# Will this change to a Trainium2 kernel pass its check?

The kernel runs 3 model parts in a row (vith, stable3, phimoe) on the 8 cores of one Trainium2 chip. It is written with Tile and Bass and kept as a source tree under src/, which a build step joins into one file. The check builds it, runs it in the instruction-level simulator with the race detector on, and compares the outputs with a reference. The source before the change passes.

## The change

~~~diff
--- a/src/phimoe/experts.py
+++ b/src/phimoe/experts.py
@@ -46,7 +46,7 @@
     T = k.t
     for u in range(2):
         lo = c * 1024 + u * 512
-        yield slot[:, u, :], T.back[:, i * 128 : i * 128 + 128], T.yx2[:, lo : lo + 512], True, True
+        yield slot[:, u, :], T.back2[:, i * 128 : i * 128 + 128], T.yx2[:, lo : lo + 512], True, True
 def landed(k, last):
     for n in range(N[last] - 3, N[last] + 1):
         k.pe.wait_ge(k.s.ld[n % 16], 16 * (n // 16 + 1))
--- a/src/phimoe/finish.py
+++ b/src/phimoe/finish.py
@@ -14,7 +14,6 @@
     if i == 0:
         pe.wait_ge(s.r_b, 2 * GAIN)
         pe.wait_ge(s.r_m, GAIN)
-        dve.wait_ge(s.r_res, GAIN)
     pe.wait_ge(s.d_free, max(d - 1, 0))
     for r in range(8):
         op = pe.matmul(out, (T.backs0, T.backs1)[i][:, r, :], T.inbox4[:, r, :], start=r == 0, stop=r == 7)
--- a/src/phimoe/further.py
+++ b/src/phimoe/further.py
@@ -9,7 +9,7 @@
     k.dve.tensor_scalar(T.route[:, 8:], T.route[:, 8:], float(SLOTS), None, OP.add)
     route.seat(k)
     route.flip_back(k, pd[1])
-    k.dve.tensor_copy(T.back[:], route.flipped(pd[1]))
+    k.dve.tensor_copy(T.back2[:], route.flipped(pd[1]))
     for q in range(4):
         eng, slot = ((k.act, pa[q // 2]), (k.dve, pd[q // 2]))[q % 2]
         multiply(k, experts.gather_pieces(k, slot, q))
--- a/src/phimoe/plan.py
+++ b/src/phimoe/plan.py
@@ -35,6 +35,7 @@
     "part4": (143360, (128, 2, 2048), BF, 8, 9),
     "yx2": (151552, (128, 2048), BF, 8, 9),
     "extra": (155648, (128, 2, 256), BF, 8, 9),
+    "back2": (156672, (128, 256), BF, 8, 9),
 }
 EARLY = ["g_p", "b_p", "gates", "gates_all"]
 FIRST = [f"gate{x}{i}" for i in range(PIECES - 1) for x in range(2)]
--- a/src/phimoe/route.py
+++ b/src/phimoe/route.py
@@ -25,10 +25,11 @@
         pe.matmul(ps[:, 72:88], T.one_all[:], T.chosen_all[:, i], start=i == 0, stop=i == 1)
     pe.matmul(ps[:, 8:72], T.one_all[:], T.upper[:, :64], start=True, stop=True).then_inc(s.d_full, 1)
     dve.wait_ge(s.d_full, d + 1)
-    dve.tensor_copy(T.route[:, :4], ps[:, :4])
-    dve.tensor_reduce(T.count[:], ps[:, 72:88], AX.X, OP.max).then_inc(s.gate, 1)
+    dve.tensor_scalar(T.route[:, :4], ps[:, :4], 50.0, None, OP.add)
+    dve.tensor_reduce(T.route[:, 4:5], ps[:, 72:88], AX.X, OP.max)
     dve.tensor_copy(T.route[:, 8:], ps[:, 8:72]).then_inc(s.d_free, 1)
     dve.wait_ge(s.d_free, d + 1)
+    dve.tensor_scalar(T.count[:], T.route[:, 4:5], 50.0, None, OP.add).then_inc(s.gate, 1)
     seat(k).then_inc(s.gate, 1)
     return d + 1
 def seat(k):
--- a/src/schedule.py
+++ b/src/schedule.py
@@ -19,7 +19,7 @@
     tc, nc, s, outs, counted, gathered, every = k.tc, k.nc, k.s, k.outs, k.t.count, k.t.y1g, (k.t.every20, k.t.every21)
     y0 = nc.dram_tensor("y0_all", [768, 1280], BF, addr_space="Shared")
     y1 = nc.dram_tensor("y1_first", [256, 2560], BF, addr_space="Shared")
-    done = {(s.r_y00, PAIR_GAIN): [y0[:, :]], (s.r_y01, PAIR_GAIN): [y0[:, :]], (s.r_y10, PAIR_GAIN): [y1[:, :]], (s.r_y11, GAIN): [gathered[:]]}
+    done = {(s.r_y00, PAIR_GAIN): [y0[:, :]], (s.r_y01, PAIR_GAIN): [y0[:, :]], (s.r_y10, PAIR_GAIN): [y1[:, :]], (s.r_y11, GAIN): [gathered[:]], (s.r_res, GAIN): [k.t.res[:]]}
     with tc.tile_critical(name="main", done=done):
         a, d = vith.front(k)
         a, d = vith.attention(k, a, d)
~~~

## Review

No result has been printed yet. The diff moves the write of back in further.py and its read in experts.py to back2, edits the count path in route.py and moves the s.r_res wait into done. What does plan.py place around byte 156672, and how long does each neighbour live?

~~~text
$ cat -n src/phimoe/plan.py | sed -n '1,75p'
1	from concourse import mybir
2	from src.common.types import BF, F32
3	from src.phimoe.config import PIECES
4	TENSORS = {
5	    "gates": (8352, (128, 2, 2), BF, 0, 8),
6	    "gates_all": (8896, (128, 2, 16), BF, 0, 8),
7	    "chosen_all": (8960, (128, 2, 16), BF, 4, 8),
8	    "gates_f": (11808, (128, 4), F32, 4, 8),
9	    "chosen": (11840, (128, 4), F32, 4, 8),
10	    "chosen_b": (11872, (128, 4), BF, 4, 8),
11	    "count": (11904, (128, 1), mybir.dt.int32, 4, 8),
12	    "route": (11936, (128, 72), F32, 4, 8),
13	    "pick": (12224, (128, 2, 128), BF, 4, 8),
14	    "pick_g": (12736, (128, 2, 128), BF, 4, 8),
15	    "back": (13248, (128, 256), BF, 4, 8),
16	    "w_gate": (75776, (128, 14, 896), BF, 3, 8),
17	    "w_gate_b": (100864, (128, 2, 896), BF, 4, 8),
18	    "w_upm": (104448, (128, 16, 896), BF, 4, 8),
19	    "w_dn_b": (62720, (128, 3, 2048), BF, 7, 8),
20	    "w_dn_a": (31744, (128, 4, 2048), BF, 8, 8),
21	    "h": (58624, (64, 2048), BF, 7, 7),
22	    "hall": (190336, (128, 2, 2048), BF, 7, 8),
23	    "hid_rows": (4768, (128, 512), BF, 8, 8),
24	    "sg": (48128, (128, 448), F32, 8, 8),
25	    "hid4": (29696, (128, 4, 128), BF, 8, 8),
26	    "hxT": (25600, (128, 16, 128), BF, 8, 8),
27	    "yx": (165376, (128, 2048), BF, 9, 9),
28	    "backs0": (50944, (128, 8, 128), BF, 6, 9),
29	    "backs1": (162816, (128, 8, 128), BF, 6, 9),
30	    "inbox4": (200576, (128, 8, 256), BF, 8, 9),
31	    "res": (198528, (128, 2, 256), BF, 7, 9),
32	    "y2": (199552, (128, 2, 256), BF, 8, 9),
33	    "every20": (75776, (128, 8, 256), BF, 9, 9),
34	    "every21": (79872, (128, 8, 256), BF, 9, 9),
35	    "part4": (143360, (128, 2, 2048), BF, 8, 9),
36	    "yx2": (151552, (128, 2048), BF, 8, 9),
37	    "extra": (155648, (128, 2, 256), BF, 8, 9),
38	}
39	EARLY = ["g_p", "b_p", "gates", "gates_all"]
40	FIRST = [f"gate{x}{i}" for i in range(PIECES - 1) for x in range(2)]
41	MIDDLE = [f"gate{x}{PIECES - 1}" for x in range(2)] + [f"up{x}{i}" for i in range(2) for x in range(2)]
42	MIDDLE_B = [f"up{x}{i}" for i in range(2, PIECES) for x in range(2)]
43	LATE_B = [f"dn1{j}" for j in range(3)]
44	LATE_A = [f"dn0{j}" for j in range(3)] + ["dn03", "dn13"]
~~~

Lines 15 and 37 place back at 13248, and extra at 155648 with 2*256*2 = 1024 bytes, so extra ends at 156672, where back2 starts; back2 runs 512 bytes to 157184. The phimoe table alone does not show what other tables put in 156672 to 157184. How does schedule.py order the phases, and what does the done map cover at the end of the critical section?

~~~text
$ cat -n src/schedule.py | sed -n '1,75p'
1	from src.common.exchange import GAIN, PAIR_GAIN, SENT
2	from src.common.sections import finished
3	from src.common.types import BF
4	from src.phimoe import further
5	from src.phimoe import order as phimoe
6	from src.stable3 import order as stable3
7	from src.vith import order as vith
8	def settle(k):
9	    s, pool = k.s, k.pool
10	    vith_sends = (s.t_mix, 1), (s.t_h2, 6), (s.t_n, 2), (s.t_p0, 2), (s.t_p1, 2), (s.t_p2, 2)
11	    other_sends = (s.t_q0, 4), (s.t_q1, 4), (s.t_h, 1), (s.t_m, 1), (s.t_y, 7), (s.t_cr, 3), (s.hello, 1)
12	    for sem, n in vith_sends + other_sends:
13	        pool.wait_ge(sem, SENT * n)
14	def store(k, out, src):
15	    k.nc.sync.dma_start(out=out, in_=src, cond=k.pid == 0)
16	def store_rows(k, out, rows):
17	    store(k, out.rearrange("(a b) n -> b a n", b=16), rows[:, :].rearrange("(a b) n -> b a n", b=16))
18	def run(k):
19	    tc, nc, s, outs, counted, gathered, every = k.tc, k.nc, k.s, k.outs, k.t.count, k.t.y1g, (k.t.every20, k.t.every21)
20	    y0 = nc.dram_tensor("y0_all", [768, 1280], BF, addr_space="Shared")
21	    y1 = nc.dram_tensor("y1_first", [256, 2560], BF, addr_space="Shared")
22	    done = {(s.r_y00, PAIR_GAIN): [y0[:, :]], (s.r_y01, PAIR_GAIN): [y0[:, :]], (s.r_y10, PAIR_GAIN): [y1[:, :]], (s.r_y11, GAIN): [gathered[:]]}
23	    with tc.tile_critical(name="main", done=done):
24	        a, d = vith.front(k)
25	        a, d = vith.attention(k, a, d)
26	        a, d = vith.owner(k, a, d)
27	        a, d = vith.mlp_groups(k, a, d)
28	        a, d = stable3.first(k, a, d, y0)
29	        a, d = stable3.second(k, a, d, y1)
30	        k.sp.wait_ge(s.r_h, GAIN)
31	        a, d = phimoe.first_pass(k, a, d)
32	        settle(k)
33	        done |= finished(k, "main", a, d)
34	    (count,) = nc.values_load_multi_w_load_instructions(
35	        counted[0:1, 0:1], min_val=0, max_val=256, skip_runtime_bounds_check_because="a count of 256 tokens", bass_reorder=False
36	    )[1]
37	    store_rows(k, outs[0], y0)
38	    store_rows(k, outs[1][:256, :], y1)
39	    further.passes(k, count)
40	    store(k, outs[1][256:, :].rearrange("(i q) n -> q i n", i=2), gathered[:])
41	    done = {(s.r_y20, GAIN): [every[0][:]], (s.r_y21, GAIN): [every[1][:]]}
42	    with tc.tile_critical(name="phimoe_down", done=done):
43	        a, d = phimoe.output(k, 0, 0)
44	        k.pool.wait_ge(s.t_y, 9 * SENT)
45	        done |= finished(k, "phimoe_down", a, d)
46	    for i in range(2):
47	        store(k, outs[2][128 * i : 128 * i + 128, :], every[i][:].rearrange("p r n -> p (r n)"))
48	    k.close.close()
~~~

The edits in route.py change the writer of count and add 50.0 to columns 0 to 3. What are the old and surrounding lines of route.py, and how is route used after seat?

~~~text
$ cat -n src/phimoe/route.py | sed -n '1,75p'
1	from src.common.exchange import push
2	from src.common.stream import N
3	from src.common.types import AX, BF, OP
4	from src.phimoe.config import SLOTS
5	def choose(k, after_d):
6	    s, T, dve = k.s, k.t, k.dve
7	    for n in (N["gates"], N["gates_all"]):
8	        dve.wait_ge(s.ld[n % 16], 16 * (n // 16 + 1))
9	    dve.wait_ge(s.d_free, after_d)
10	    dve.tensor_scalar(T.chosen_all[:], T.gates_all[:], 0.0, None, OP.not_equal)
11	    dve.tensor_copy(T.gates_f[:], T.gates[:].rearrange("p i x -> p (i x)")).then_inc(s.gate, 1)
12	    dve.wait_ge(s.gate, 1)
13	    dve.tensor_scalar(T.chosen[:], T.gates_f[:], 0.0, None, OP.not_equal)
14	    dve.tensor_scalar(T.chosen_b[:], T.gates_f[:], 0.0, None, OP.not_equal).then_inc(s.gate, 1)
15	def places(k, d):
16	    s, T, pe, dve = k.s, k.t, k.pe, k.dve
17	    ps = k.pd[d % 2][:, 0]
18	    pe.wait_ge(s.gate, 2)
19	    pe.wait_ge(s.d_free, max(d - 1, 0))
20	    first, second = T.chosen_b[:, :2], T.chosen_b[:, 2:]
21	    pe.matmul(ps[:, 0:2], T.upper[:], first, start=True, stop=True)
22	    pe.matmul(ps[:, 2:4], T.upper[:], second, start=True, stop=False)
23	    pe.matmul(ps[:, 2:4], T.one_all[:], first, start=False, stop=True)
24	    for i in range(2):
25	        pe.matmul(ps[:, 72:88], T.one_all[:], T.chosen_all[:, i], start=i == 0, stop=i == 1)
26	    pe.matmul(ps[:, 8:72], T.one_all[:], T.upper[:, :64], start=True, stop=True).then_inc(s.d_full, 1)
27	    dve.wait_ge(s.d_full, d + 1)
28	    dve.tensor_copy(T.route[:, :4], ps[:, :4])
29	    dve.tensor_reduce(T.count[:], ps[:, 72:88], AX.X, OP.max).then_inc(s.gate, 1)
30	    dve.tensor_copy(T.route[:, 8:], ps[:, 8:72]).then_inc(s.d_free, 1)
31	    dve.wait_ge(s.d_free, d + 1)
32	    seat(k).then_inc(s.gate, 1)
33	    return d + 1
34	def seat(k):
35	    T, dve = k.t, k.dve
36	    row = T.route[:, 8:]
37	    for i in range(2):
38	        for x in range(2):
39	            c = slice(2 * i + x, 2 * i + x + 1)
40	            cols = slice(x * SLOTS, x * SLOTS + SLOTS)
41	            dve.tensor_scalar(T.pick[:, i, cols], row, T.route[:, c], T.chosen[:, c], OP.is_equal, OP.mult)
42	            op = dve.tensor_scalar(T.pick_g[:, i, cols], row, T.route[:, c], T.gates_f[:, c], OP.is_equal, OP.mult)
43	    return op
44	def first_pass(k, d):
45	    s, T, pe, dve = k.s, k.t, k.pe, k.dve
46	    pe.wait_ge(s.gate, 4)
47	    pe.wait_ge(s.d_free, max(d - 1, 0))
48	    flip_back(k, k.pd[d % 2]).then_inc(s.d_full, 1)
49	    dve.wait_ge(s.d_full, d + 1)
50	    dve.tensor_copy(T.back[:], flipped(k.pd[d % 2])).then_inc(s.d_free, 1)
51	    return d + 1
52	def send(k):
53	    T = k.t
54	    for i, backs in enumerate((T.backs0, T.backs1)):
55	        push(k, backs[:], T.back[:, i * 128 : i * 128 + 128], k.s.r_b, k.s.t_y, repeat="R p n -> S p R n")
56	def flipped(slot):
57	    return slot[:, 0, :128].bitcast(BF)
58	def flip_back(k, slot):
59	    out = flipped(slot).rearrange("p (i t) -> p i t", i=2)
60	    for i in range(2):
61	        op = k.pe.transpose(out[:, i, :], k.t.pick_g[:, i, :], k.t.eye[:])
62	    return op
~~~

The diff makes further.py write back2 in place of back. What surrounds this write, and what is ordered against it on the PE?

~~~text
$ cat -n src/phimoe/further.py | sed -n '1,70p'
1	import concourse.bass as bass
2	from concourse.kernels.custom_comms import collective
3	from src.common.softmax import multiply
4	from src.common.types import ALL, BF, FN, OP
5	from src.phimoe import experts, route
6	from src.phimoe.config import PASSES, SLOTS, UNITS
7	def one(k):
8	    T, pa, pd = k.t, k.pa, k.pd
9	    k.dve.tensor_scalar(T.route[:, 8:], T.route[:, 8:], float(SLOTS), None, OP.add)
10	    route.seat(k)
11	    route.flip_back(k, pd[1])
12	    k.dve.tensor_copy(T.back[:], route.flipped(pd[1]))
13	    for q in range(4):
14	        eng, slot = ((k.act, pa[q // 2]), (k.dve, pd[q // 2]))[q % 2]
15	        multiply(k, experts.gather_pieces(k, slot, q))
16	        experts.gathered(k, eng, slot, q)
17	    multiply(k, experts.unit_pieces(k, pa[1], "gate"))
18	    multiply(k, experts.unit_pieces(k, pd[1], "up"))
19	    k.act.activation(T.sg[:], pa[1][:, 0, :UNITS], FN.Silu)
20	    k.dve.tensor_tensor(T.hid_rows[:, :UNITS], T.sg[:], pd[1][:, 0, :UNITS], OP.mult)
21	    experts.flip_units(k, pa[0])
22	    experts.flipped_units(k, k.act.copy, pa[0])
23	    for c, slot in enumerate((pa[0], pd[0], pa[1], pd[1])):
24	        multiply(k, experts.down_pieces(k, slot, c))
25	        k.dve.tensor_copy(T.yx2[:, c * 512 : c * 512 + 512], slot[:, 0, :])
26	    for i in range(2):
27	        for c, slot in enumerate((pa[1], pd[1])):
28	            multiply(k, experts.back_pieces(k, slot, i, c))
29	            sums = T.part4[:, i, c * 1024 : c * 1024 + 1024].rearrange("p (u n) -> p u n", u=2)
30	            k.dve.tensor_tensor(sums, slot[:], sums, OP.add)
31	def add(k):
32	    nc, T = k.nc, k.t
33	    part, total = (nc.dram_tensor(n, [256, 2048], BF) for n in ("further_part", "further_total"))
34	    nc.sync.dma_start(out=part.rearrange("(i p) n -> p i n", i=2), in_=T.part4[:])
35	    collective(k.tc, "AllReduce", OP.add, ALL, ins=[part[:, :]], outs=[total[:, :]])
36	    nc.sync.dma_start(out=T.extra[:], in_=total.rearrange("(i p) n -> p i n", i=2)[:, :, bass.ds(k.pid * 256, 256)])
37	    k.dve.tensor_tensor(T.res[:], T.res[:], T.extra[:], OP.add)
38	def passes(k, count, n=1):
39	    with k.tc.If(count > n * SLOTS, preferred_fallthrough_block=False):
40	        if n == 1:
41	            k.dve.memset(k.t.part4[:], 0.0)
42	        one(k)
43	        if n < PASSES - 1:
44	            passes(k, count, n + 1)
45	        if n == 1:
46	            add(k)
~~~

Line 37 of further.py reads and writes res on the DVE. Lines 9 to 12 of further.py use route and back. How does arena.py turn the phase pair of back2 into an allocation?

~~~text
$ cat -n src/common/arena.py | sed -n '1,26p'
1	from concourse import mybir
2	from src.common.consts import TENSORS as CONSTS
3	from src.phimoe.plan import TENSORS as PHIMOE
4	from src.stable3.plan import TENSORS as STABLE3
5	from src.vith.plan import TENSORS as VITH
6	BASE, END = 16640, 229344
7	TABLE = {**CONSTS, **VITH, **STABLE3, **PHIMOE}
8	def size(shape, dtype):
9	    n = mybir.dt.size(dtype)
10	    for d in shape[1:]:
11	        n *= d
12	    return n
13	def check_plan():
14	    rows = [(o, o + size(sh, dt), a, b, n) for n, (o, sh, dt, a, b) in TABLE.items()]
15	    for i, (lo, hi, a, b, n) in enumerate(rows):
16	        assert lo % 32 == 0 and BASE + hi <= END, (n, lo, hi)
17	        for lo2, hi2, a2, b2, m in rows[:i]:
18	            assert hi <= lo2 or hi2 <= lo or b < a2 or b2 < a, f"{n} {lo}-{hi} phases {a}-{b} and {m} {lo2}-{hi2} phases {a2}-{b2}"
19	def place(k):
20	    check_plan()
21	    nc = k.nc
22	    k.close.enter_context(nc.sbuf_tensor("arena", [128, END - BASE], mybir.dt.uint8))
23	    k.t = type("Tensors", (), {})()
24	    for name, (offset, shape, dtype, _, _) in TABLE.items():
25	        setattr(k.t, name, nc.alloc_sbuf_tensor_at(name, list(shape), dtype, offset=BASE + offset))
26	    k.pa, k.pd = ([nc.alloc_psum_tensor(f"{r}{i}", [128, 2, 512], mybir.dt.float32) for i in range(2)] for r in ("pa", "pd"))
~~~

The hazards to check are a changed pass count from the 50.0 offset, the bytes of back2, the new order of r_res and the gate count. What are SLOTS and PASSES, and where is each used over src/?

~~~text
$ grep -rnE 'SLOTS|PASSES|s\.gate\b|r_res|T\.count|t\.count|\.route\b|GAIN =|SENT =|T\.res|t\.res|\.back2|T\.back\b' src
src/schedule.py:19:    tc, nc, s, outs, counted, gathered, every = k.tc, k.nc, k.s, k.outs, k.t.count, k.t.y1g, (k.t.every20, k.t.every21)
src/common/exchange.py:2:GAIN = 16
src/common/exchange.py:3:PAIR_GAIN = 32
src/common/exchange.py:4:SENT = 16
src/common/sems.py:15:    "r_n1", "r_n2", "r_h", "r_b", "r_res",
src/phimoe/experts.py:49:        yield slot[:, u, :], T.back[:, i * 128 : i * 128 + 128], T.yx2[:, lo : lo + 512], True, True
src/phimoe/config.py:2:SLOTS = 64
src/phimoe/config.py:3:PASSES = 4
src/phimoe/route.py:4:from src.phimoe.config import SLOTS
src/phimoe/route.py:11:    dve.tensor_copy(T.gates_f[:], T.gates[:].rearrange("p i x -> p (i x)")).then_inc(s.gate, 1)
src/phimoe/route.py:12:    dve.wait_ge(s.gate, 1)
src/phimoe/route.py:14:    dve.tensor_scalar(T.chosen_b[:], T.gates_f[:], 0.0, None, OP.not_equal).then_inc(s.gate, 1)
src/phimoe/route.py:18:    pe.wait_ge(s.gate, 2)
src/phimoe/route.py:28:    dve.tensor_copy(T.route[:, :4], ps[:, :4])
src/phimoe/route.py:29:    dve.tensor_reduce(T.count[:], ps[:, 72:88], AX.X, OP.max).then_inc(s.gate, 1)
src/phimoe/route.py:30:    dve.tensor_copy(T.route[:, 8:], ps[:, 8:72]).then_inc(s.d_free, 1)
src/phimoe/route.py:32:    seat(k).then_inc(s.gate, 1)
src/phimoe/route.py:36:    row = T.route[:, 8:]
src/phimoe/route.py:40:            cols = slice(x * SLOTS, x * SLOTS + SLOTS)
src/phimoe/route.py:41:            dve.tensor_scalar(T.pick[:, i, cols], row, T.route[:, c], T.chosen[:, c], OP.is_equal, OP.mult)
src/phimoe/route.py:42:            op = dve.tensor_scalar(T.pick_g[:, i, cols], row, T.route[:, c], T.gates_f[:, c], OP.is_equal, OP.mult)
src/phimoe/route.py:46:    pe.wait_ge(s.gate, 4)
src/phimoe/route.py:50:    dve.tensor_copy(T.back[:], flipped(k.pd[d % 2])).then_inc(s.d_free, 1)
src/phimoe/route.py:55:        push(k, backs[:], T.back[:, i * 128 : i * 128 + 128], k.s.r_b, k.s.t_y, repeat="R p n -> S p R n")
src/phimoe/further.py:6:from src.phimoe.config import PASSES, SLOTS, UNITS
src/phimoe/further.py:9:    k.dve.tensor_scalar(T.route[:, 8:], T.route[:, 8:], float(SLOTS), None, OP.add)
src/phimoe/further.py:12:    k.dve.tensor_copy(T.back[:], route.flipped(pd[1]))
src/phimoe/further.py:37:    k.dve.tensor_tensor(T.res[:], T.res[:], T.extra[:], OP.add)
src/phimoe/further.py:39:    with k.tc.If(count > n * SLOTS, preferred_fallthrough_block=False):
src/phimoe/further.py:43:        if n < PASSES - 1:
src/phimoe/finish.py:6:    push(k, k.t.res[:], k.t.y1[ROWS, :2048], k.s.r_res, k.s.t_y, rearrange="R (i p) (S n) -> S (R p) i n", sizes={"i": 2, "S": 8})
src/phimoe/finish.py:17:        dve.wait_ge(s.r_res, GAIN)
src/phimoe/finish.py:23:    dve.tensor_tensor(T.y2[:, i], out, T.res[:, i], OP.add).then_inc(s.d_free, 1)
~~~

Line 23 of finish.py reads res on the DVE. The bytes 156672 to 157184 must be compared with the other tables. Which of the tiles of stable3 lie over 156672 to 157184, and until which phase?

~~~text
$ cat -n src/stable3/plan.py | sed -n '1,33p'
1	from src.common.types import BF, F32
2	TENSORS = {
3	    "row3": (9856, (1, 2, 480), BF, 2, 7),
4	    "acc3": (11776, (1, 2, 480), F32, 2, 3),
5	    "cs": (15616, (128, 4, 20), BF, 0, 7),
6	    "sn": (15776, (128, 4, 20), BF, 0, 7),
7	    "angles": (15936, (128, 2, 4, 10), BF, 0, 7),
8	    "raw3": (101376, (128, 3, 2, 10, 320), BF, 0, 3),
9	    "w3": (31744, (128, 10, 3, 320), BF, 2, 7),
10	    "tmp3": (195456, (128, 2, 960), F32, 2, 3),
11	    "alln": (190336, (128, 2, 8, 10, 32), BF, 4, 6),
12	    "hn": (200576, (128, 10, 512), BF, 4, 7),
13	    "w_o3": (16384, (128, 3, 2560), BF, 5, 7),
14	    "P3a0": (53504, (128, 2, 384), BF, 5, 7),
15	    "P3a1": (55040, (128, 2, 384), BF, 5, 7),
16	    "P3b0": (56576, (128, 2, 512), BF, 5, 7),
17	    "P3b1": (186496, (128, 2, 512), BF, 6, 7),
18	    "qkT3": (133120, (128, 8, 512), BF, 5, 7),
19	    "qk3": (141312, (128, 4, 8, 128), BF, 5, 7),
20	    "v3": (149504, (128, 4, 4, 81), BF, 5, 7),
21	    "part3": (152576, (128, 2, 2560), BF, 6, 7),
22	    "y1": (178816, (96, 2560), BF, 7, 9),
23	    "y1b": (20480, (96, 2560), BF, 8, 8),
24	    "y1g": (133120, (128, 2, 2560), BF, 8, 9),
25	    "mix3": (4768, (128, 4, 384), BF, 4, 7),
26	    "inbox3": (165376, (128, 2, 2560), BF, 5, 8),
27	    "mT3": (175616, (128, 2, 3, 128), BF, 5, 7),
28	    "rot": (210816, (128, 2, 8, 20), F32, 5, 7),
29	    "turn": (2848, (128, 2, 8, 20), F32, 5, 7),
30	}
31	SMALL = ["g_s", "b_s", "cos", "sin"]
32	EARLY = ["q0", "q1", "k0", "k1", "v0", "v1"]
33	LATE = ["w_o30", "w_o31", "w_o32"]
~~~

Arena check in arena.py lines 17 to 18 passes for back2 against part3 (152576 + 10240 = 162816, phases 6 to 7) and y1g (133120 + 10240 = 143360). PASSES is 4 and SLOTS 64, with SLOTS*PASSES = 256. The If in line 39 of further.py and the load in line 34 of schedule.py depend on Tile. Which pages of docs/ describe done, tile_critical and If?

~~~text
$ grep -rnE 'tile_critical|done=|tc\.If|values_load' docs
(library or docs, not printed)
~~~

docs/SKILL.md line 168 and programming-models/02-tile.md lines 118 to 160 were pointed to for sections with done. What do those lines say about keys, the tiles listed, and waits after a section?

~~~text
$ cat -n docs/trainium-docs/programming-models/02-tile.md | sed -n '84,163p'
(library or docs, not printed)
~~~

Which waits stand around send_input and route.send in stable3/order.py?

~~~text
$ cat -n src/stable3/order.py | sed -n '40,106p'
40	    d = scored = scores(k, t, a, d, cols)
41	    a, d = also("scores", a, d)
42	    a = qkv.project(k, "v", u, a)
43	    if t == 2:
44	        phimoe_load.late(k, a)
45	    qkv.rotate(k, u, rows)
46	    d = lifted = attend.lift_tile(k, t, d, scored)
47	    a = weighed = weights(k, t, a, lifted)
48	    a = cols = qkv.columns(k, u, a)
49	    a, d = also("weights", a, d)
50	    d = mixed = attend.values(k, t, d, weighed)
51	    d = scored = scores(k, u, a, d, cols)
52	    a = flipped = out_proj.flip_mix(k, t, a, mixed)
53	    a, d = also("mix", a, d)
54	    a, d = chunk(k, t, 0, a, d, flipped)
55	    d = lifted = attend.lift_tile(k, u, d, scored)
56	    a, d = chunk(k, t, 1, a, d, flipped)
57	    if t == 0:
58	        k.act.wait_ge(k.s.t_p0, 2 * SENT)
59	    a = weighed = weights(k, u, a, lifted)
60	    for c in (2, 3):
61	        a, d = chunk(k, t, c, a, d, flipped)
62	    d = mixed = attend.values(k, u, d, weighed)
63	    a, d = also("values", a, d)
64	    a = flipped = out_proj.flip_mix(k, u, a, mixed)
65	    for c in range(4):
66	        a, d = chunk(k, u, c, a, d, flipped)
67	        if t == 0 and c == 1:
68	            qkv.order_tokens(k, 1)
69	    return a, d
70	def first(k, a, d, y0):
71	    held = a
72	    def tokens(a, d):
73	        return a, vith_finish.flip_group(k, 8, 1, d)
74	    def down(i):
75	        def part(a, d):
76	            a, d = mlp.down(k, 2, i, a, d, held)
77	            mlp.send(k, 2, i, a, d)
78	            return a, d
79	        return part
80	    def last(a, d):
81	        d = fold(k, 2, d)
82	        phimoe_load.late_b(k, d)
83	        return a, d
84	    a, d = pair(k, 0, a, d, v=tokens, weights=down(0), mix=down(1), values=last)
85	    for u, n in ((1, 2), (0, 1)):
86	        vith_finish.send_rows(k, y0, u, n)
87	    route.send(k)
88	    return a, d
89	def second(k, a, d, y1):
90	    rows = []
91	    def fold_rows(a, d):
92	        for h in range(2):
93	            a = finish.fold_first(k, h, a)
94	            rows.append(a)
95	        finish.give_credit(k, a)
96	        phimoe_finish.send_input(k, a)
97	        return a, d
98	    def norm(a, d):
99	        phimoe_norm.root(k, 9, rows)
100	        return a, d
101	    def send(a, d):
102	        phimoe_norm.send(k, 9)
103	        return a, d
104	    a, d = pair(k, 2, a, d, scores=fold_rows, weights=norm, mix=send)
105	    finish.send_first(k, y1, rows[1])
106	    return a, d
~~~

The positions in route come from matmuls with upper and one_all. How does consts.py build upper, and which const tiles lie above 150000?

~~~text
$ cat -n src/common/consts.py | sed -n '1,43p'
1	from src.common.types import AX, BF, EPS, F32, NEG, OP
2	COLS = {"g_a": (0, 10), "b_a": (10, 10), "g_m": (20, 10), "b_m": (30, 10), "b_up": (40, 5), "g_s": (45, 20), "b_s": (65, 20), "g_p": (85, 16), "b_p": (101, 16)}
3	TENSORS = {
4	    "eye": (0, (128, 128), BF, 0, 8),
5	    "low": (256, (128, 128), BF, 0, 8),
6	    "lowT": (512, (128, 128), BF, 0, 8),
7	    "one_row": (768, (1, 128), BF, 0, 8),
8	    "sel": (1024, (128, 2, 32), BF, 0, 8),
9	    "cols": (1152, (128, 117), BF, 0, 8),
10	    "colf": (1408, (128, 117), F32, 0, 8),
11	    "eps": (1888, (128, 2), F32, 0, 8),
12	    "st": (1920, (128, 3, 4, 6), F32, 0, 8),
13	    "mv": (2208, (128, 3, 8), F32, 0, 8),
14	    "rcp": (2304, (128, 2, 8), F32, 0, 8),
15	    "upper": (7840, (128, 128), BF, 0, 8),
16	    "one_all": (8096, (128, 128), BF, 0, 8),
17	    "zero": (8384, (128, 128), F32, 0, 0),
18	}
19	def make(k):
20	    t, s, dve, pool = k.t, k.s, k.dve, k.pool
21	    pool.memset(t.zero[:], 0.0).then_inc(s.cst, 1)
22	    pool.wait_ge(s.cst, 1)
23	    pool.affine_select(t.eye[:], t.zero[:], pattern=[[-1, 128]], compare_op=OP.not_equal, fill=1.0, base=0, channel_multiplier=1).then_inc(s.cst, 1)
24	    pool.affine_select(t.low[:], t.zero[:], pattern=[[-1, 128]], compare_op=OP.is_ge, fill=NEG, base=0, channel_multiplier=1)
25	    pool.affine_select(t.lowT[:], t.zero[:], pattern=[[1, 128]], compare_op=OP.is_ge, fill=NEG, base=0, channel_multiplier=-1)
26	    pool.memset(t.qk[:], 1.0).then_inc(s.cst, 1)
27	    pool.affine_select(t.upper[:], t.zero[:], pattern=[[-1, 128]], compare_op=OP.is_ge, fill=1.0, base=0, channel_multiplier=1)
28	    pool.memset(t.one_all[:], 1.0).then_inc(s.cst, 1)
29	    dve.memset(t.eps[:, 0:1], EPS)
30	    dve.memset(t.eps[:, 1:2], -0.5)
31	    dve.memset(t.one_row[:], 1.0)
32	    dve.memset(t.sel[:], 0.0)
33	    dve.memset(t.v[:, :, :, 80:81], 1.0).then_inc(s.cst_d, 1)
34	def make_sel(k):
35	    t, s, dve = k.t, k.s, k.dve
36	    dve.wait_ge(s.cst, 2)
37	    dve.wait_ge(s.cst_d, 1)
38	    with k.nc.allow_low_precision("sums of 0 and 1"):
39	        for i in range(2):
40	            op = dve.tensor_reduce(t.sel[:, i, i * 16 : i * 16 + 16], t.eye[:].rearrange("p (r q) -> p q r", q=16), AX.X, OP.add)
41	    op.then_inc(s.cst_d, 1)
42	def col(k, name, j, rows=slice(0, 128)):
43	    return k.t.colf[rows, COLS[name][0] + j : COLS[name][0] + j + 1]
~~~

consts.py line 27 fills upper with 1 where the row number is less than the column number, so places count from 0 and the offset gives 50 to count+49. back2 lies in part3[:, 0] (152576 to 157696), which ends before pass 2 only if sends are over. How are part3 sends waited for?

~~~text
$ cat -n src/stable3/out_proj.py | sed -n '1,45p'
1	from src.common.exchange import GAIN, SENT, scatter_tile
2	from src.common.flip import blocks
3	from src.common.stream import N
4	def flip_mix(k, i, a, after_d):
5	    s, T, pe = k.s, k.t, k.pe
6	    out = blocks(k.pa[a % 2], 3, 128)
7	    pe.wait_ge(s.d_free, after_d)
8	    pe.wait_ge(s.a_free, max(a - 1, 0))
9	    for j in range(3):
10	        op = pe.transpose(out[:, j, :], T.mix3[:, i, j * 128 : j * 128 + 128], T.eye[:])
11	    op.then_inc(s.a_full, 1)
12	    k.act.wait_ge(s.a_full, a + 1)
13	    k.act.copy(T.mT3[:, i % 2], out).then_inc(s.a_free, 1)
14	    return a + 1
15	def project(k, i, c, n, after_a):
16	    s, T, pe = k.s, k.t, k.pe
17	    eng, free, full, ps = ((k.act, s.a_free, s.a_full, k.pa), (k.dve, s.d_free, s.d_full, k.pd))[c % 2]
18	    ps, sent = ps[n % 2], (s.t_q0, s.t_q1)[i % 2]
19	    if c == 0:
20	        pe.wait_ge(s.a_free, after_a)
21	        pe.wait_ge(s.cst, 5)
22	        for w in ("w_o30", "w_o31", "w_o32"):
23	            pe.wait_ge(s.ld[N[w] % 16], 16 * (N[w] // 16 + 1))
24	    pe.wait_ge(free, max(n - 1, 0))
25	    for u in range(2):
26	        lo = c * 640 + u * 320
27	        for j in range(3):
28	            op = pe.matmul(ps[:, u, :320], T.mT3[:, i % 2, j, :], T.w_o3[:, j, lo : lo + 320], start=j == 0, stop=j == 2)
29	    op.then_inc(full, 1)
30	    eng.wait_ge(full, n + 1)
31	    if i >= 2:
32	        eng.wait_ge(sent, 2 * SENT)
33	    out = T.part3[:, i % 2, c * 640 : c * 640 + 640].rearrange("p (u n) -> p u n", u=2)
34	    (eng.copy if eng is k.act else eng.tensor_copy)(out, ps[:, :, :320]).then_inc(free, 1)
35	    return n + 1
36	def send(k, i, h, after_a, after_d):
37	    s, T = k.s, k.t
38	    cols = slice(h * 1280, h * 1280 + 1280)
39	    if i == 1 and h == 1:
40	        k.pool.wait_ge(s.hn, 4)
41	    if i == 2 and h == 0:
42	        k.pool.wait_ge(s.cr2, GAIN)
43	    k.pool.wait_ge(s.a_free, after_a)
44	    k.pool.wait_ge(s.d_free, after_d)
45	    scatter_tile(k, T.inbox3[:, i % 2, cols], T.part3[:, i % 2, cols], (s.r_in2, s.r_in3)[h], (s.t_q0, s.t_q1)[i % 2])
~~~

out_proj.py lines 33 and 34 show part3 written by a copy and line 45 shows it read by a send after Pool waits, 02-tile.md line 160 says that an access to a hand-placed tensor left out of done waits for all earlier work, and settle waits for t_q0 and t_q1. Not opened, among other things: the real largest count, the collective and the vith table. Does the changed kernel pass the check?

## Verdict

1. The change adds 50.0 to places and count, moves the further passes' back to back2, and replaces the DVE wait for r_res by a done entry.
2. Offset: upper gives places from 0 (consts.py 27), so slots run from 50 to count+49. further.py 39 runs a pass for each 64 below count+50, and line 9 moves the row by 64. PASSES 4 covers 256 slots, enough up to a count of 206. The real largest count was not seen; it is likely below that.
3. gate still gets four increments; count is written after the wait on d_free that follows the reduce, and seat brings the fourth (route.py 30 to 32, 46). Columns 4 and 8 onwards do not overlap.
4. Bytes: extra ends at 155648 + 1024 = 156672, where back2 starts. part3 covers back2 in phases 6 to 7. Its Pool sends are awaited in settle through t_q0 and t_q1; 02-tile.md 160 orders accesses to a hand-placed tensor left out of done behind earlier work. The further passes' write and read move to back2 together.
5. res: done makes the later reads in further.py 37 and finish.py 23 wait for r_res at 16 (02-tile.md 143 to 153), also for add, which had no such wait before.
6. The heaviest risk is the further passes with their AllReduce, likely entered now. The collective was not opened and stays open, likely harmless. The kernel likely passes.

Forecast: passes.

## The check

~~~text
tile_stack_vith_stable3_phimoe.py: 45 modules, 1657 lines
Relative error of output 0 in the simulator: 3.509e-03
Relative error of output 1 in the simulator: 5.019e-03
Relative error of output 2 in the simulator: 6.123e-03
1 passed
~~~

## What the pass rests on

The check passed with relative errors up to 6.123e-03 but did not show why, nor whether a further pass ran. Does the result depend on count carrying the same 50.0 as the places, so that the If in further.py line 39 opens for slots at 64 and above?

The 50.0 added to count keeps it in step with the places, which now run from 50. The If in further.py line 39 compares count with 64. Without the 50.0, the largest real count, likely below 64 (256 tokens, 16 gates columns), leaves the If closed on each core. Tokens with places at 64 and above then match no slot of the first pass and lose their expert output. Output 2 should fail the comparison with wrong values, while outputs 0 and 1 should not change and no race or deadlock should appear.

~~~diff
--- a/src/phimoe/route.py
+++ b/src/phimoe/route.py
@@ -29,7 +29,7 @@
     dve.tensor_reduce(T.route[:, 4:5], ps[:, 72:88], AX.X, OP.max)
     dve.tensor_copy(T.route[:, 8:], ps[:, 8:72]).then_inc(s.d_free, 1)
     dve.wait_ge(s.d_free, d + 1)
-    dve.tensor_scalar(T.count[:], T.route[:, 4:5], 50.0, None, OP.add).then_inc(s.gate, 1)
+    dve.tensor_scalar(T.count[:], T.route[:, 4:5], 0.0, None, OP.add).then_inc(s.gate, 1)
     seat(k).then_inc(s.gate, 1)
     return d + 1
 def seat(k):
~~~

Wrong values are likely: the build and the race detector should pass, outputs 0 and 1 should keep their errors of 3.509e-03 and 5.019e-03, and output 2 likely exceeds the tolerance because tokens beyond the 14th place of an expert are dropped.

~~~text
tile_stack_vith_stable3_phimoe.py: 45 modules, 1657 lines
Relative error of output 0 in the simulator: 3.509e-03
Relative error of output 1 in the simulator: 5.019e-03
Relative error of output 2 in the simulator: 2.049e-01
E   AssertionError: relative error 2.049090e-01 > 2e-2 in output 2
E   assert 0.20490896520955 < 0.02
1 failed
~~~

## Why

In the changed src/phimoe/route.py, the places in the first four columns of route and count both gain 50.0. The If in src/phimoe/further.py line 39 compares count with multiples of SLOTS, 64, and so opens further passes for places beyond the first 64 slots. With the 50.0 taken from count alone, output 2 failed at 2.049e-01, above 2e-2, while outputs 0 and 1 kept their errors. This bears out the tie between count and places; the largest count was not printed. The runs do not isolate the move to back2 or the done entry for r_res. Output 2 held where count and places carried the same offset, none in the source before the change and 50.0 in the changed one, and failed where only the places carried it.

Read before the verdict: src/phimoe/plan.py:1-75, src/schedule.py:1-75, src/phimoe/route.py:1-75, src/phimoe/further.py:1-70, src/common/arena.py:1-26, src/stable3/plan.py:1-33, docs/trainium-docs/programming-models/02-tile.md:84-163, src/stable3/order.py:40-106, src/common/consts.py:1-43, src/stable3/out_proj.py:1-45.
